# Will this change to a Trainium2 kernel pass its check?

The kernel runs 3 model parts in a row (tinystar, lstm, stablelm) on the 8 cores of one Trainium2 chip. It is written with Tile and Bass and kept as a source tree under src/, which a build step joins into one file. The check builds it, runs it in the instruction-level simulator with the race detector on, and compares the outputs with a reference. The source before the change passes.

## The change

~~~diff
--- a/src/duet.py
+++ b/src/duet.py
@@ -37,37 +37,43 @@
     def spread(self, s):
         n = heads.rotate(s, self.sl)
         heads.spread(s, self.arena, self.c, self.sl, n)
-    def warm(self, n):
-        return lambda s: cell.warm(s, self.arena, self.c, self.ls, n)
     def pieces(self):
         low, high = (0, 1), (2, 3)
         return (
-            (self.pump(1), self.second_drive, self.own_inputs(0), self.by_step(2), self.by_step(3), self.drive(1, low), self.turn(2), self.warm(4)),
-            (self.pump(1), self.own_inputs(1), self.drive(1, high), self.turn(4), self.warm(6)),
-            (self.pump(1), self.project(0), self.first_rows, self.by_step(4), self.turn(4), self.warm(6)),
-            (self.pump(1), self.by_step(5), self.own_inputs(2), self.drive(2, low), self.drive(2, high), self.statistics, self.turn(3), self.warm(4)),
-            (self.pump(1), self.turned, self.by_step(6), self.turn(4), self.warm(6)),
-            (self.pump(1), self.by_step(7), self.own_inputs(3), self.drive(3, low), self.drive(3, high), self.qkv(0), self.warm(4)),
-            (self.pump(1), self.qkv(1), self.project(1), self.turn(4), self.warm(4)),
-            (self.pump(1), self.spread, self.project(2), self.turn(4), self.warm(6)),
+            (self.pump(1), self.second_drive, self.own_inputs(0), self.by_step(2), self.by_step(3), self.drive(1, low), self.turn(1)),
+            (self.pump(1), self.own_inputs(1), self.drive(1, high), self.turn(3)),
+            (self.pump(1), self.project(0), self.first_rows, self.by_step(4), self.by_step(5), self.drive(2, low), self.turn(2)),
+            (self.pump(1), self.own_inputs(2), self.drive(2, high), self.statistics, self.by_step(6), self.by_step(7), self.turn(3)),
+            (self.pump(1), self.own_inputs(3), self.turned, self.drive(3, low), self.turn(2)),
+            (self.pump(1), self.drive(3, high), self.qkv(0)),
+            (self.pump(1), self.qkv(1), self.project(1), self.turn(1)),
+            (self.pump(1), self.qkv(2), self.project(2)),
         )
-    def run(self, x, send_outputs):
+    def sends(self):
+        ls, sl, gather = self.ls, self.sl, self.exchange.gather
+        inputs = lambda n: lambda: start.send_inputs(ls, self.exchange, n)
+        tokens = lambda n: lambda: self.outputs.tokens(self.exchange, ls, n)
+        rows = lambda i: lambda: self.outputs.rows(self.exchange, ls, i)
+        return ((inputs(4), inputs(5)), (inputs(6), inputs(7)), (lambda: gather(sl.x[:], ls.first[:]),), (tokens(0), tokens(1)),
+                (tokens(2), tokens(3), rows(0)), (tokens(4), tokens(5)), (tokens(6), tokens(7), rows(1)), (rows(2),))
+    def run(self, x, outputs):
+        self.outputs = outputs
         lanes, arena, c, ls, sl = self.lanes, self.arena, self.c, self.ls, self.sl
         start.turned(lanes, arena, c, ls, x, self.exchange)
         start.start_state(lanes, arena, c, ls)
         with Section(lanes, "wait") as s:
-            self.keys.turn(s, 4)
-        for n, pieces in enumerate(self.pieces()):
-            steps.run(lanes, arena, c, ls, n, self.exchange, pieces)
-            if n == 2:
-                self.exchange.gather(sl.x[:], ls.first[:])
+            self.keys.turn(s, 5)
+        for n, (pieces, sends) in enumerate(zip(self.pieces(), self.sends())):
+            steps.run(lanes, arena, c, ls, n, self.exchange, pieces, sends)
             if n == 3:
                 norm.power(lanes, c, sl)
         with Section(lanes, "last_rows") as s:
             self.stream.pump(s, len(self.stream.loads) - self.stream.sent)
             self.keys.turn(s, 32 - self.keys.next)
+            self.spread(s)
             self.project(3)(s)
-        send_outputs()
+        outputs.rows(self.exchange, ls, 3)
+        outputs.store(0)
         with Section(lanes, "decode") as s:
             d = attend.Decode(s, arena, c, sl)
             d.prepare()
--- a/src/lstm/cell.py
+++ b/src/lstm/cell.py
@@ -2,6 +2,10 @@
 from src.lstm.config import CELL, FORGET, FT, IN, KT, OUT, PER, PITCH, SEQS
 def gates_of(arena, i):
     return arena.bank(2 * (i % 2), 2)
+def fold(s, p):
+    both = p.w_in[:, 0:2, :]
+    s.dve.mark(s.lanes.nc.vector.tensor_tensor(both, both, p.w_in[:, FT:KT, :], Alu.add))
+    s.done(s.dve, p.w_in)
 def by_step(s, lane, p, i, t):
     src = p.xt[2 * i + t]
     view = src[:].rearrange("p r (f b) -> p f b r", f=FT)
@@ -14,8 +18,8 @@
     s.claim(s.pe, ("inputs", i), ("gates", i % 2))
     for q in quarters:
         out = gates[:, q * PITCH + steps[0] * SEQS:q * PITCH + (steps[-1] + 1) * SEQS]
-        for k in range(KT):
-            nc.tensor.matmul(out, lhsT=p.w_in[:, k, q * P:(q + 1) * P], rhs=p.xs[i][:, steps[0]:steps[-1] + 1, k % FT, :], start=i > 0 and q % 2 == 0 and k == 0, stop=False,
+        for k in range(FT):
+            nc.tensor.matmul(out, lhsT=p.w_in[:, k, q * P:(q + 1) * P], rhs=p.xs[i][:, steps[0]:steps[-1] + 1, k, :], start=i > 0 and q % 2 == 0 and k == 0, stop=False,
                              skip_group_check=True)
         last = nc.tensor.matmul(out, lhsT=p.b_in[:, q * P:(q + 1) * P], rhs=c.ones[:, 0:len(steps) * SEQS], start=False, stop=False,
                                 skip_group_check=True)
@@ -31,11 +35,6 @@
                 first = s.pe.mark(last)
     s.done(s.pe, p.w_back, arena.pairs[i % 2], at=s.pe.mark(last))
     return first, s.pe.n
-def warm(s, arena, c, p, n):
-    s.claim(s.pe, 7)
-    for _ in range(n):
-        last = s.lanes.nc.tensor.matmul(arena.bank(7), lhsT=c.ident[:], rhs=p.w_back[:, 0, :], start=True, stop=True)
-    s.done(s.pe, p.w_back, c.ident, arena.pairs[3], at=s.pe.mark(last))
 def advance(s, arena, p, i, t, ready):
     nc, gates = s.lanes.nc, gates_of(arena, i)
     view = gates.rearrange("p (q n) -> p q n", n=PITCH)[:, :, t * SEQS:(t + 1) * SEQS]
--- a/src/lstm/plan.py
+++ b/src/lstm/plan.py
@@ -15,7 +15,7 @@
         self.prod = act.take("ls_prod", [P, 2, SEQS], F32)
         self.xsend = act.take("ls_xsend", [P, STEPS, FT, PER], BF16)
         self.yt = act.take("ls_yt", [P, 2, SEQS], BF16)
-        self.y1 = act.take("ls_y1", [SEQS, STEPS, P], BF16)
+        self.y1 = [act.take(f"ls_y1{i}", [SEQS, 2, P], BF16) for i in range(4)]
         self.y0 = arena.region("act", skip=46080).take("y0", [P, FT * P], BF16)
         const = arena.region("const", skip=11 * 1024)
         self.w_own = const.take("ls_w_own", [P, KT, P], BF16)
--- a/src/lstm/project.py
+++ b/src/lstm/project.py
@@ -20,10 +20,10 @@
         last = nc.tensor.transpose(ps[:, t * P:(t + 1) * P], p.yt[:, t, :], c.ident[:])
     n = s.pe.mark(last)
     s.act.wait(s.pe, n)
-    s.give(bank, s.act, s.act.mark(nc.scalar.copy(p.y1[:, 2 * i:2 * i + 2, :].rearrange("p t u -> p (t u)"), ps)))
+    s.give(bank, s.act, s.act.mark(nc.scalar.copy(p.y1[i][:].rearrange("p t u -> p (t u)"), ps)))
     s.done(s.pe, p.w_own, p.state[i], p.yt, c.ident, arena.pairs[bank // 2])
     s.done(s.dve, p.yt, p.b_own, p.xown, arena.pairs[bank // 2])
-    s.done(s.act, p.y1, arena.pairs[bank // 2])
+    s.done(s.act, p.y1[i], arena.pairs[bank // 2])
 def first_rows(s, arena, c, p, bank):
     nc = s.lanes.nc
     ps = arena.bank16(bank)[:, 0:P]
--- a/src/lstm/start.py
+++ b/src/lstm/start.py
@@ -1,5 +1,6 @@
 from src.common.order import Section
 from src.common.types import P
+from src.lstm import cell
 from src.lstm.config import EARLY, FIRST_I, FT, KT, PER, SEQS
 def turned(lanes, arena, c, p, x, exchange):
     nc = lanes.nc
@@ -42,6 +43,7 @@
         s.act.wait(s.pe, n)
         s.act.mark(nc.scalar.copy(p.cell[0][:], ps[:, 0:SEQS]))
         s.act.mark(nc.scalar.copy(p.b_own[:], ps[:, SEQS:SEQS + 1]))
+        cell.fold(s, p)
         s.done(s.pe, *p.h0, p.c0, p.b_row, c.ident, arena.pairs[2])
         s.done(s.dve, p.h0t, arena.pairs[2])
         s.done(s.act, p.cell[0], p.b_own, arena.pairs[2])
--- a/src/lstm/steps.py
+++ b/src/lstm/steps.py
@@ -1,8 +1,6 @@
 from src.common.order import Section
 from src.lstm import cell
-from src.lstm.config import EARLY, STEPS
-from src.lstm.start import send_inputs
-def run(lanes, arena, c, p, n, exchange, pieces):
+def run(lanes, arena, c, p, n, exchange, pieces, after):
     i, t = divmod(n, 2)
     with Section(lanes, f"step{n}") as s:
         if n == 0:
@@ -22,6 +20,6 @@
         for piece in pieces:
             piece(s)
     exchange.gather(p.state[i][:, t], p.send[t][:])
-    if EARLY + n < STEPS:
-        send_inputs(p, exchange, EARLY + n)
+    for piece in after:
+        piece()
 
--- /dev/null
+++ b/src/outputs.py
@@ -0,0 +1,25 @@
+from src.common.types import BF16, P
+from src.lstm.config import SEQS, STEPS
+from src.tinystar.config import D
+PARTS = 8
+class Outputs:
+    def __init__(self, nc, outs):
+        self.nc, self.outs = nc, outs
+        self.y0 = nc.dram_tensor("y0all", [P, 8, D], BF16, addr_space="Shared")
+        self.y1 = [nc.dram_tensor(f"y1all{i}", [SEQS, 8, 2 * P], BF16, addr_space="Shared") for i in range(STEPS // 2)]
+    def buffers(self):
+        return [self.y0[:, :, :], *(t[:, :, :] for t in self.y1)]
+    def tokens(self, exchange, ls, n):
+        cols = slice(n * D // PARTS, (n + 1) * D // PARTS)
+        exchange.gather(self.y0[:, :, cols], ls.y0[:, cols])
+    def rows(self, exchange, ls, i):
+        exchange.gather(self.y1[i][:, :, :], ls.y1[i][:].rearrange("b t u -> b (t u)"))
+    def store(self, n):
+        if n == 0:
+            self.nc.sync.dma_start(out=self.outs[0].rearrange("(i c) d -> i c d", c=8), in_=self.y0[:, :, :])
+        for i, t in enumerate(self.y1):
+            for k in range(2):
+                first = (2 * i + k) * SEQS
+                rows = self.outs[1][first:first + SEQS, :].rearrange("b (r u) -> b r u", u=P)
+                self.nc.sync.dma_start(out=rows, in_=t[:, :, k * P:(k + 1) * P])
+
--- a/src/schedule.py
+++ b/src/schedule.py
@@ -3,40 +3,40 @@
 from src.common.exchange import Exchange
 from src.common.order import Lanes, Section
 from src.common.stream import Stream
-from src.common.types import BF16, P
 from src.duet import Duet
+from src.outputs import PARTS, Outputs
 from src.lstm import load as lstm_load
-from src.lstm.config import SEQS, STEPS
+from src.lstm.config import STEPS
 from src.lstm.plan import Plan as LstmPlan
 from src.stablelm import load as stablelm_load
 from src.stablelm.keys import Keys
 from src.stablelm.plan import Plan as StablelmPlan
 from src.tinystar import layers as tinystar
 from src.tinystar import load as tinystar_load
-from src.tinystar.config import D
 from src.tinystar.plan import Plan as TinystarPlan
-SENDS = 2 + STEPS + STEPS + 1 + 2 + 2 + 1
+SENDS = 2 + STEPS + STEPS + 1 + PARTS + STEPS // 2 + 2 + 1
 def all_loads(ins, c, ts, ls, sl):
     first, second = tinystar_load.loads(ins, ts, 0), tinystar_load.loads(ins, ts, 1)
-    keys = stablelm_load.cache(sl.keys, ins["stablelm_k_past"])
+    halves = stablelm_load.cache(sl.keys, ins["stablelm_k_past"], 2)
+    keys = [halves[i:i + 2] for i in range(0, len(halves), 2)]
     values = stablelm_load.cache(sl.values, ins["stablelm_v_past"], 2)
     w_q, w_k, w_v, w_o = stablelm_load.weights(ins, sl)
     slots = ts.slots.tensors
     w_back, w_in, h0a, h0b, c0, *rest = lstm_load.loads(ins, c, ls)
     start = [w_v.over(slots[6]), w_in.over(slots[0]), w_back.over(slots[1]), h0a.over(slots[0]), h0b.over(slots[1]), c0.over(slots[6]), *rest]
     wkv, w_q1, w_o1 = second[:3]
-    return [*first, *keys[:2], wkv, w_q1, w_o1, *second[3:9], w_q, w_k, *keys[2:4], *second[9:], *keys[4:7], *start, keys[7], *values, w_o]
+    return [*first, *keys[0], *keys[1], wkv, w_q1, w_o1, *second[3:9], w_q, w_k, *keys[2], *keys[3], *second[9:], *keys[4], *start,
+            *(half for pair in keys[5:] for half in pair), *values, w_o]
 def run(tc, ins, outs):
     nc = tc.nc
     arena, lanes = Arena(nc), Lanes(tc)
     ts, ls, sl = TinystarPlan(arena), LstmPlan(arena), StablelmPlan(arena)
-    y0all = nc.dram_tensor("y0all", [P, 8, D], BF16, addr_space="Shared")
-    y1all = nc.dram_tensor("y1all", [SEQS, 8, STEPS * P], BF16, addr_space="Shared")
+    outputs = Outputs(nc, outs)
     c = Consts(lanes, arena)
     stream = Stream(lanes)
     stream.add(all_loads(ins, c, ts, ls, sl))
     keys = Keys(lanes, arena, c, sl)
-    buffers = [*(t[:] for t in (*ts.kvall, *ls.xt, *ls.state, sl.x, *sl.mixall, sl.y2all)), y0all[:, :, :], y1all[:, :, :]]
+    buffers = [*(t[:] for t in (*ts.kvall, *ls.xt, *ls.state, sl.x, *sl.mixall, sl.y2all)), *outputs.buffers()]
     vectors = lanes.dma("sl_vectors")
     with Exchange(tc, SENDS, buffers) as exchange:
         def between():
@@ -45,14 +45,7 @@
         def before_last():
             with Section(lanes, "sl_columns") as s:
                 stablelm_load.columns(s, arena, c, sl, 4)
-        tinystar.run(lanes, arena, c, ts, stream, exchange, ins, between, before_last)
-        def send_outputs():
-            exchange.gather(y0all[:, :, :], ls.y0[:])
-            exchange.gather(y1all[:, :, :], ls.y1[:].rearrange("b s u -> b (s u)"))
-            nc.sync.dma_start(out=outs[0].rearrange("(i c) d -> i c d", c=8), in_=y0all[:, :, :])
-            for n in range(STEPS):
-                rows = outs[1][n * SEQS:(n + 1) * SEQS, :].rearrange("b (r u) -> b r u", u=P)
-                nc.sync.dma_start(out=rows, in_=y1all[:, :, n * P:(n + 1) * P])
-        Duet(lanes, arena, c, ls, sl, keys, stream, exchange).run(ts.x, send_outputs)
+        tinystar.run(lanes, arena, c, ts, stream, exchange, ins, between, before_last, keys)
+        Duet(lanes, arena, c, ls, sl, keys, stream, exchange).run(ts.x, outputs)
     nc.sync.dma_start(out=outs[2][:, :], in_=sl.y2all[:].rearrange("b r n -> b (r n)"))
 
--- a/src/stablelm/heads.py
+++ b/src/stablelm/heads.py
@@ -20,21 +20,18 @@
         s.give(6 + h, lane)
         s.done(lane, p.ht, p.vec, arena.pairs[3])
     s.done(s.pe, p.xn, c.ident, arena.pairs[3])
-def project(s, arena, c, p, part):
+def project(s, arena, c, p, n):
     nc = s.lanes.nc
-    s.claim(s.pe, 6 + part)
-    for n in ((0, 1), (2,))[part]:
-        ps = arena.bank(6 + part)[:, n % 2 * OWN:(n % 2 + 1) * OWN]
-        for k in range(KT):
-            nc.tensor.matmul(ps, lhsT=p.ht[:, k, :], rhs=p.w[n][:, k, :], start=n != 1 and k == 0, stop=False, skip_group_check=True)
-        bias = p.bias[:, n * OWN:(n + 1) * OWN]
-        last = nc.tensor.matmul(ps, lhsT=c.ones[:, 0:P], rhs=bias, start=False, stop=True, skip_group_check=True)
-        s.done(s.pe, p.w[n], at=s.pe.mark(last))
-    lane, do = (s.dve, nc.vector.tensor_copy) if part else (s.act, nc.scalar.copy)
-    lane.wait(s.pe, s.pe.n)
-    cols = slice(0, 2 * OWN) if part == 0 else slice(2 * OWN, 3 * OWN)
-    s.give(6 + part, lane, lane.mark(do(p.qkv[:, cols], arena.bank(6 + part)[:, 0:cols.stop - cols.start])))
-    s.done(s.pe, p.ht, p.bias, c.ones, arena.pairs[3])
+    bank, cols = 6 + n % 2, slice(n * OWN, (n + 1) * OWN)
+    s.claim(s.pe, bank)
+    ps = arena.bank(bank)[:, 0:OWN]
+    for k in range(KT):
+        nc.tensor.matmul(ps, lhsT=p.ht[:, k, :], rhs=p.w[n][:, k, :], start=k == 0, stop=False)
+    k = s.pe.mark(nc.tensor.matmul(ps, lhsT=c.ones[:, 0:P], rhs=p.bias[:, cols], start=False, stop=True))
+    lane, do = (s.dve, nc.vector.tensor_copy) if n % 2 else (s.act, nc.scalar.copy)
+    lane.wait(s.pe, k)
+    s.give(bank, lane, lane.mark(do(p.qkv[:, cols], ps)))
+    s.done(s.pe, p.ht, p.w[n], p.bias, c.ones, arena.pairs[3])
     s.done(lane, p.qkv, arena.pairs[3])
 def rotate(s, p):
     nc = s.lanes.nc
--- a/src/stablelm/keys.py
+++ b/src/stablelm/keys.py
@@ -23,6 +23,7 @@
             k = s.pe.mark(last)
             lane.wait(s.pe, k)
             self.copied[q] = (lane, lane.mark((nc.scalar.copy if lane is s.act else nc.vector.tensor_copy)(block, ps)))
+            s.give(4 + q % 2, *self.copied[q])
             s.done(s.pe, tensor, self.c.ident, self.arena.pairs[2])
             s.done(lane, tensor, self.arena.pairs[2])
         self.next += n
--- a/src/tinystar/ffn.py
+++ b/src/tinystar/ffn.py
@@ -21,6 +21,7 @@
 def up(s, arena, p, l, weights, tiles):
     nc, groups = s.lanes.nc, []
     for g, bank in enumerate(UP_BANKS):
+        s.claim(s.pe, bank)
         if g >= 4:
             s.pe.wait(s.act, groups[g - 4])
         for i in range(4):
@@ -40,7 +41,7 @@
                                                 bias=p.vec[l][:, B_UP + t:B_UP + t + 1]))
         groups.append(n)
     return groups
-def run(lanes, arena, c, p, l, stream, loads):
+def run(lanes, arena, c, p, l, cached, stream, loads):
     pairs = arena.pairs
     with Section(lanes, f"out{l}") as s:
         w_o = p.slots.take()
@@ -52,6 +53,8 @@
         s.done(s.dve, pairs[1], *p.x)
     norm.power(lanes, c, p)
     with Section(lanes, f"ffn{l}") as s:
+        if l:
+            cached.turn(s, 3, (s.act,))
         tiles = normed(s, arena, c, p, l, G_M, B_M)
         s.done(s.dve, p.mv, p.xn)
         ups = [p.slots.take() for _ in range(4)]
--- a/src/tinystar/layers.py
+++ b/src/tinystar/layers.py
@@ -1,18 +1,18 @@
 from src.tinystar import attend, ffn, project, start
 from src.tinystar.config import E, LAYERS
-def run(lanes, arena, c, p, stream, exchange, ins, between, before_last):
+def run(lanes, arena, c, p, stream, exchange, ins, between, before_last, keys):
     gap, vectors = start.run(lanes, arena, c, p, stream, ins)
     for l in range(LAYERS):
-        project.run(lanes, arena, c, p, l)
+        project.run(lanes, arena, c, p, l, keys)
         exchange.gather(p.kvall[l][:], p.kv[:])
         if l == 0:
             start.later(lanes, arena, c, p, ins, gap, vectors)
-        attend.run(lanes, arena, c, p, l, stream, (7, 10)[l])
+        attend.run(lanes, arena, c, p, l, stream, (7, 12)[l])
         if l == 0:
             start.second_vectors(lanes, arena, c, p)
             lanes.nc.gpsimd.memset(p.qt[E:E + 1, :, :], 0.0)
             between()
         else:
             before_last()
-        ffn.run(lanes, arena, c, p, l, stream, ((1, 6), (1, 14))[l])
+        ffn.run(lanes, arena, c, p, l, keys, stream, ((1, 8), (1, 12))[l])
 
--- a/src/tinystar/project.py
+++ b/src/tinystar/project.py
@@ -32,6 +32,7 @@
     nc = s.lanes.nc
     for n in range(HEADS // 2):
         out = arena.bank(2 + n)[:, 0:P]
+        s.claim(s.pe, 2 + n)
         ready = chain(s, out, lambda k: w[:, k, n * P:(n + 1) * P], p, tiles)
         for half, lane in enumerate((s.act, s.dve)):
             h, rows = 2 * n + half, slice(half * E, (half + 1) * E)
@@ -47,9 +48,11 @@
     s.done(s.pe, p.ht, *arena.pairs[1:])
     s.done(s.dve, p.qt, p.vec[l])
     s.done(s.act, p.qt, p.vec[l])
-def run(lanes, arena, c, p, l):
+def run(lanes, arena, c, p, l, cached):
     norm.power(lanes, c, p)
     with Section(lanes, f"project{l}") as s:
+        if l:
+            cached.turn(s, 3, (s.act,))
         tiles = normed(s, arena, c, p, l, G_A, B_A)
         s.done(s.dve, p.mv, p.xn, *p.x)
         keys_values(s, arena, p, l, tiles)
~~~

## Review

The diff makes Keys.turn in src/stablelm/keys.py give PSUM banks 4 and 5 and calls it inside the tinystar sections project1 and ffn1. Which key tensors, banks and lanes does turn use, and what does it wait for before it writes?

~~~text
$ cat -n src/stablelm/keys.py | sed -n '1,40p'
1	from src.common.types import P
2	from src.stablelm.config import CHUNK
3	BLOCK = 4
4	class Keys:
5	    def __init__(self, lanes, arena, c, p):
6	        self.nc, self.arena, self.c, self.p = lanes.nc, arena, c, p
7	        self.next, self.section, self.copied = 0, None, {}
8	    def turn(self, s, n, lanes=None):
9	        if self.section is not s:
10	            self.section, self.copied = s, {}
11	        nc, lanes = self.nc, lanes or (s.dve, s.act)
12	        for q in range(self.next, self.next + n):
13	            at, ps = q * BLOCK % CHUNK, self.arena.bank16(4 + q % 2)
14	            tensor = self.p.keys[q * BLOCK // CHUNK]
15	            block = tensor[:, at:at + BLOCK, :].rearrange("p b n -> p (b n)")
16	            lane = lanes[q % len(lanes)]
17	            s.arrived(s.pe, tensor)
18	            s.claim(s.pe, 4 + q % 2)
19	            if q - 2 in self.copied:
20	                s.pe.wait(*self.copied[q - 2])
21	            for i in range(8):
22	                last = nc.tensor.transpose(ps[:, i * P:(i + 1) * P], block[:, i * P:(i + 1) * P], self.c.ident[:])
23	            k = s.pe.mark(last)
24	            lane.wait(s.pe, k)
25	            self.copied[q] = (lane, lane.mark((nc.scalar.copy if lane is s.act else nc.vector.tensor_copy)(block, ps)))
26	            s.done(s.pe, tensor, self.c.ident, self.arena.pairs[2])
27	            s.done(lane, tensor, self.arena.pairs[2])
28	        self.next += n
~~~

Turn transposes in bank 4 + q % 2, copies back in place, waits on arrived, claim and the copy of q - 2, and now gives the bank with its own copy of q. What do claim, give, arrived and done do inside a Section?

~~~text
$ cat -n src/common/order.py | sed -n '1,80p'
1	class Lane:
2	    def __init__(self, engine, sem):
3	        self.engine, self.sem, self.n, self.seen = engine, sem, 0, {}
4	    def mark(self, inst, by=1):
5	        inst.then_inc(self.sem, by)
6	        self.n += by
7	        return self.n
8	    def wait(self, other, n):
9	        if n > self.seen.get(other, 0):
10	            self.engine.wait_ge(other.sem, n)
11	            self.seen[other] = n
12	    def wait_self(self):
13	        self.wait(self, self.n)
14	class Lanes:
15	    def __init__(self, tc):
16	        nc = tc.nc
17	        self.tc, self.nc = tc, nc
18	        self.pe = Lane(nc.tensor, tc.alloc_semaphore("lane_pe"))
19	        self.act = Lane(nc.scalar, tc.alloc_semaphore("lane_act"))
20	        self.dve = Lane(nc.vector, tc.alloc_semaphore("lane_dve"))
21	        self.pool = Lane(nc.gpsimd, tc.alloc_semaphore("lane_pool"))
22	        self.sp = Lane(nc.sync, None)
23	        self.dmas = []
24	    def dma(self, name):
25	        lane = Lane(None, self.tc.alloc_semaphore(name))
26	        self.dmas.append(lane)
27	        return lane
28	class Section:
29	    def __init__(self, lanes, name):
30	        self.lanes, self.name, self.keys, self.credits, self.arrivals = lanes, name, {}, {}, {}
31	        self.pe, self.act, self.dve, self.pool, self.sp = lanes.pe, lanes.act, lanes.dve, lanes.pool, lanes.sp
32	    def _all(self):
33	        return [self.pe, self.act, self.dve, self.pool, self.sp, *self.lanes.dmas]
34	    def __enter__(self):
35	        for lane in self._all():
36	            lane.n, lane.seen = 0, {}
37	        self.guard = self.lanes.tc.tile_critical(name=self.name, done=self.keys)
38	        self.guard.__enter__()
39	        return self
40	    def done(self, lane, *tensors, at=None):
41	        self.keys.setdefault((lane.sem, lane.n if at is None else at), []).extend(t[:] for t in tensors)
42	    def give(self, what, lane, n=None):
43	        self.credits.setdefault(what, []).append((lane, lane.n if n is None else n))
44	    def claim(self, lane, *what):
45	        for one in what:
46	            for other, n in self.credits.pop(one, ()):
47	                lane.wait(other, n)
48	    def arrived(self, lane, tensor):
49	        for dma, n in self.arrivals.get(tensor.name, ()):
50	            lane.wait(dma, n)
51	    def load(self, lane, out, in_, *tensors, engine=None):
52	        n = lane.mark((engine or self.lanes.nc.sync).dma_start(out=out, in_=in_), 16)
53	        if tensors:
54	            self.done(lane, *tensors)
55	        return n
56	    def __exit__(self, *args):
57	        if args[0] is None:
58	            for lane in self._all():
59	                if lane.n:
60	                    self.keys.setdefault((lane.sem, lane.n), [])
61	        return self.guard.__exit__(*args)
~~~

Credits are popped at claim, live for one Section, and claim waits for just the given banks; lane counts restart per section. In project1 the three key blocks now stand before normed, keys_values and the query loop. Which banks do these use, and does each writer in banks 4 and 5 claim them?

~~~text
$ cat -n src/tinystar/project.py | sed -n '1,68p'
1	from src.common import norm
2	from src.common.order import Section
3	from src.common.types import P, Act, Alu
4	from src.tinystar.config import B_A, B_KV, B_Q, D, E, G_A, HALF, HEADS, KT, PER, ROWS, SCALE
5	def normed(s, arena, c, p, l, gain, bias):
6	    vec = p.vec[l]
7	    ready = norm.centre(s, p.xn[:, 0:HALF], p.x[0][:], p)
8	    ready = norm.centre(s, p.xn[:, HALF:D], p.x[1][:], p)
9	    tiles = []
10	    for h, lane in enumerate((s.dve, s.act)):
11	        ps = arena.bank16(6 + h)
12	        n = norm.turn(s, c, 6 + h, ps, [p.xn[:, k::KT] for k in range(3 * h, 3 * h + 3)], ready)
13	        lane.wait(s.pe, n)
14	        for i in range(3):
15	            k = 3 * h + i
16	            out = norm.scale(s, lane, p.ht[:, k, :], ps[:, i * P:(i + 1) * P], vec[:, gain + k:gain + k + 1], vec[:, bias + k:bias + k + 1])
17	            tiles.append((lane, out))
18	    return tiles
19	def chain(s, out, weights, p, tiles):
20	    for k in range(KT):
21	        s.pe.wait(*tiles[k])
22	        last = s.lanes.nc.tensor.matmul(out, lhsT=weights(k), rhs=p.ht[:, k, :], start=k == 0, stop=k == KT - 1)
23	    return s.pe.mark(last)
24	def keys_values(s, arena, p, l, tiles):
25	    out = arena.bank(0)[:, 0:P]
26	    n = chain(s, out, lambda k: p.wkv[l][:, k, :], p, tiles)
27	    s.dve.wait(s.pe, n)
28	    s.dve.mark(s.lanes.nc.vector.tensor_scalar(p.kv[:], out, p.vec[l][:, B_KV:B_KV + 1], None, Alu.add))
29	    s.done(s.dve, p.kv, arena.pairs[0])
30	    s.done(s.pe, p.wkv[l], arena.pairs[0])
31	def queries(s, arena, p, l, w, tiles):
32	    nc = s.lanes.nc
33	    for n in range(HEADS // 2):
34	        out = arena.bank(2 + n)[:, 0:P]
35	        ready = chain(s, out, lambda k: w[:, k, n * P:(n + 1) * P], p, tiles)
36	        for half, lane in enumerate((s.act, s.dve)):
37	            h, rows = 2 * n + half, slice(half * E, (half + 1) * E)
38	            dst = p.qt[0:E, h // PER, :].rearrange("p (m h i) -> p m h i", h=PER, i=ROWS)[:, :, h % PER, :]
39	            src, bias = out[rows].rearrange("p (m i) -> p m i", i=ROWS), p.vec[l][rows, B_Q + h:B_Q + h + 1]
40	            lane.wait(s.pe, ready)
41	            if half:
42	                lane.mark(nc.vector.tensor_scalar(dst, src, SCALE, bias, Alu.mult, Alu.add))
43	            else:
44	                lane.mark(nc.scalar.activation(dst, src, Act.Identity, bias=bias, scale=SCALE))
45	            s.done(lane, arena.pairs[1 + n // 2])
46	    p.slots.free(s, w)
47	    s.done(s.pe, p.ht, *arena.pairs[1:])
48	    s.done(s.dve, p.qt, p.vec[l])
49	    s.done(s.act, p.qt, p.vec[l])
50	def run(lanes, arena, c, p, l):
51	    norm.power(lanes, c, p)
52	    with Section(lanes, f"project{l}") as s:
53	        tiles = normed(s, arena, c, p, l, G_A, B_A)
54	        s.done(s.dve, p.mv, p.xn, *p.x)
55	        keys_values(s, arena, p, l, tiles)
56	        s.done(s.pe, p.xn, c.ident)
57	        queries(s, arena, p, l, p.slots.take(), tiles)
58	        s.done(s.dve, p.ht, p.rstd)
59	        s.done(s.act, p.ht)
~~~

In section ffn1 three more key blocks now stand before normed, and up claims each bank of UP_BANKS. Which banks do up, normed and the down projection in ffn.py write, and where do they wait for the bank's last reader?

~~~text
$ cat -n src/tinystar/ffn.py | sed -n '1,80p'
1	from src.common import norm
2	from src.common.order import Section
3	from src.common.types import P, Act, Alu
4	from src.tinystar.config import B_M, B_UP, D, EPS, FFN, G_M, HALF, KT
5	from src.tinystar.project import normed
6	UP_BANKS = (4, 5, 0, 1, 4, 5)
7	def residual(s, arena, c, p, l, lhs, weights, row, ready):
8	    nc, n = s.lanes.nc, 6 * len(weights)
9	    for h in range(2):
10	        cols, out = slice(h * HALF, (h + 1) * HALF), arena.bank(2 + h)[:, 0:HALF]
11	        for k in range(n):
12	            ready(k)
13	            s.arrived(s.pe, weights[k // 6])
14	            nc.tensor.matmul(out, lhsT=lhs[:, k, :], rhs=weights[k // 6][:, k % 6, cols], start=k == 0, stop=False)
15	        bias = p.rows[l][:, row + cols.start:row + cols.stop]
16	        m = s.pe.mark(nc.tensor.matmul(out, lhsT=c.ones[:, 0:P], rhs=bias, start=False, stop=True))
17	        s.dve.wait(s.pe, m)
18	        s.dve.mark(nc.vector.tensor_tensor(p.x[h][:], p.x[h][:], out, Alu.add))
19	        s.dve.wait_self()
20	        s.dve.mark(nc.vector.bn_stats(p.st[:, h, :], p.x[h][:]))
21	def up(s, arena, p, l, weights, tiles):
22	    nc, groups = s.lanes.nc, []
23	    for g, bank in enumerate(UP_BANKS):
24	        if g >= 4:
25	            s.pe.wait(s.act, groups[g - 4])
26	        for i in range(4):
27	            t = 4 * g + i
28	            w = weights[t // 6][:, :, t % 6::6]
29	            for k in range(KT):
30	                s.pe.wait(*tiles[k])
31	                last = nc.tensor.matmul(arena.bank(bank)[:, i * P:(i + 1) * P], lhsT=w[:, k, :], rhs=p.ht[:, k, :], start=k == 0, stop=k == KT - 1)
32	            if i == 3 or t % 6 == 5:
33	                n = s.pe.mark(last)
34	            if t % 6 == 5:
35	                p.slots.free(s, weights[t // 6])
36	        s.act.wait(s.pe, n)
37	        for i in range(4):
38	            t = 4 * g + i
39	            n = s.act.mark(nc.scalar.activation(p.hid[:, t, :], arena.bank(bank)[:, i * P:(i + 1) * P], Act.Gelu_apprx_tanh,
40	                                                bias=p.vec[l][:, B_UP + t:B_UP + t + 1]))
41	        groups.append(n)
42	    return groups
43	def run(lanes, arena, c, p, l, stream, loads):
44	    pairs = arena.pairs
45	    with Section(lanes, f"out{l}") as s:
46	        w_o = p.slots.take()
47	        residual(s, arena, c, p, l, p.mix, [w_o], 0, lambda k: None)
48	        p.slots.free(s, w_o)
49	        stream.pump(s, loads[0])
50	        norm.finish_stats(s, p, EPS)
51	        s.done(s.pe, p.mix, p.rows[l], c.ones, pairs[1])
52	        s.done(s.dve, pairs[1], *p.x)
53	    norm.power(lanes, c, p)
54	    with Section(lanes, f"ffn{l}") as s:
55	        tiles = normed(s, arena, c, p, l, G_M, B_M)
56	        s.done(s.dve, p.mv, p.xn)
57	        ups = [p.slots.take() for _ in range(4)]
58	        groups = up(s, arena, p, l, ups, tiles)
59	        s.done(s.pe, p.ht, p.xn, pairs[0], pairs[2], pairs[3])
60	        s.done(s.act, p.ht, p.hid, p.vec[l], pairs[0], pairs[2], pairs[3])
61	        stream.pump(s, loads[1])
62	        downs = [p.slots.take() for _ in range(4)]
63	        residual(s, arena, c, p, l, p.hid, downs, D, lambda k: s.pe.wait(s.act, groups[k // 4]))
64	        p.slots.free(s, *downs)
65	        s.done(s.pe, p.hid, p.rows[l], pairs[1], c.ident, c.ones)
66	        norm.finish_stats(s, p, EPS)
67	        s.done(s.dve, p.ht, p.vec[l], pairs[1], pairs[3], *p.x)
~~~

Queries and up claim banks 4 and 5 before writing, and turn gives each with its copy, so the given credits order those writes after the key copies; queries and up give no credit for banks 4 and 5, and turn stands before them in its section; blocks 0 to 2 and 3 to 5 touch key tensors q*4//CHUNK. The key loads are split in halves in schedule.py. How does Stream.pump send loads, which lane counts them, and does arrived see loads of the same section?

~~~text
$ cat -n src/common/stream.py | sed -n '1,70p'
1	RING = 10
2	class Load:
3	    def __init__(self, tensor, *copies):
4	        self.tensor, self.copies, self.names = tensor, copies, [tensor.name]
5	    def over(self, *tensors):
6	        self.names += [t.name for t in tensors]
7	        return self
8	class Slots:
9	    def __init__(self, tensors):
10	        self.tensors, self.put, self.got = tensors, 0, 0
11	    def free(self, s, *tensors):
12	        s.done(s.pe, *tensors)
13	        for t in tensors:
14	            s.give(t.name, s.pe)
15	    def load(self, view):
16	        self.put += 1
17	        t = self.tensors[(self.put - 1) % len(self.tensors)]
18	        return Load(t, (t[:], view))
19	    def halves(self, low, high):
20	        load = self.load(low)
21	        half = load.tensor.shape[0] // 2
22	        return Load(load.tensor, (load.tensor[0:half], low), (load.tensor[half:], high))
23	    def take(self):
24	        self.got += 1
25	        return self.tensors[(self.got - 1) % len(self.tensors)]
26	class Stream:
27	    def __init__(self, lanes):
28	        self.lanes = lanes
29	        self.rings = [lanes.dma(f"ring{i}") for i in range(RING)]
30	        self.loads, self.sent = [], 0
31	    def add(self, loads):
32	        self.loads += loads
33	    def pump(self, s, n=1):
34	        for load in self.loads[self.sent:self.sent + n]:
35	            lane = self.rings[self.sent % RING]
36	            s.sp.wait(lane, lane.n)
37	            s.claim(s.sp, *load.names)
38	            for out, in_ in load.copies:
39	                s.load(lane, out, in_)
40	            s.done(lane, load.tensor)
41	            s.arrivals.setdefault(load.tensor.name, []).append((lane, lane.n))
42	            self.sent += 1
~~~

The number of loads sent before a turn depends on the pump counts and on the load lists. Where is pump called, and where are the size constant LAYERS and the tiles declared?

~~~text
$ grep -rnE 'pump\(|def (cache|weights|loads|slots|take|free)\b|^(CHUNK|EARLY|FIRST_I|HEADS|LAYERS|KT|FT|STEPS|SEQS|PER|PITCH|OWN|BLOCK|LAST|D|E|CACHE|CTX)\b|LS_LOADS|skip=|\.region\(|\.take\(' src
src/duet.py:12:    def pump(self, n):
src/duet.py:13:        return lambda s: self.stream.pump(s, n)
src/duet.py:45:            (self.pump(1), self.second_drive, self.own_inputs(0), self.by_step(2), self.by_step(3), self.drive(1, low), self.turn(2), self.warm(4)),
src/duet.py:46:            (self.pump(1), self.own_inputs(1), self.drive(1, high), self.turn(4), self.warm(6)),
src/duet.py:47:            (self.pump(1), self.project(0), self.first_rows, self.by_step(4), self.turn(4), self.warm(6)),
src/duet.py:48:            (self.pump(1), self.by_step(5), self.own_inputs(2), self.drive(2, low), self.drive(2, high), self.statistics, self.turn(3), self.warm(4)),
src/duet.py:49:            (self.pump(1), self.turned, self.by_step(6), self.turn(4), self.warm(6)),
src/duet.py:50:            (self.pump(1), self.by_step(7), self.own_inputs(3), self.drive(3, low), self.drive(3, high), self.qkv(0), self.warm(4)),
src/duet.py:51:            (self.pump(1), self.qkv(1), self.project(1), self.turn(4), self.warm(4)),
src/duet.py:52:            (self.pump(1), self.spread, self.project(2), self.turn(4), self.warm(6)),
src/duet.py:67:            self.stream.pump(s, len(self.stream.loads) - self.stream.sent)
src/duet.py:88:                    d.take(g)
src/tinystar/config.py:1:LAYERS = 2
src/tinystar/config.py:3:KT = D // 128
src/tinystar/start.py:33:    gap = arena.region("act", skip=36 * 1024).take("gap", [P, 2 * P], F32)
src/tinystar/start.py:39:        stream.pump(s, 2)
src/tinystar/project.py:57:        queries(s, arena, p, l, p.slots.take(), tiles)
src/tinystar/plan.py:6:        act = arena.region("act")
src/tinystar/plan.py:7:        self.x = [act.take(f"ts_x{h}", [P, D // 2], F32) for h in range(2)]
src/tinystar/plan.py:8:        self.kvall = [act.take("ts_kvall0", [P, 8, P], BF16)]
src/tinystar/plan.py:9:        self.wkv = [act.take("ts_wkv0", [P, KT, P], BF16)]
src/tinystar/plan.py:10:        act = arena.region("act", skip=12 * 1024)
src/tinystar/plan.py:11:        self.kvall.append(act.take("ts_kvall1", [P, 8, P], BF16))
src/tinystar/plan.py:12:        self.wkv.append(act.take("ts_wkv1", [P, KT, P], BF16))
src/tinystar/plan.py:13:        self.xn = act.take("ts_xn", [P, D], BF16)
src/tinystar/plan.py:14:        self.ht = act.take("ts_ht", [P, KT, P], BF16)
src/tinystar/plan.py:15:        self.qt = act.take("ts_qt", [P, GROUPS, 512], BF16)
src/tinystar/plan.py:16:        self.kt = act.take("ts_kt", [P, JT, P], BF16)
src/tinystar/plan.py:17:        self.kv = act.take("ts_kv", [P, P], BF16)
src/tinystar/plan.py:18:        self.vrow = act.take("ts_vrow", [P, JT, P], BF16)
src/tinystar/plan.py:19:        self.vt = act.take("ts_vt", [P, JT, E], BF16)
src/tinystar/plan.py:20:        self.st = act.take("ts_st", [P, 2, 6], F32)
src/tinystar/plan.py:21:        self.mv = act.take("ts_mv", [P, 2], F32)
src/tinystar/plan.py:22:        self.rstd = act.take("ts_rstd", [P, 1], F32)
src/tinystar/plan.py:23:        self.top = act.take("ts_top", [P, 12], BF16)
src/tinystar/plan.py:24:        self.pt = [act.take(f"ts_pt{i}", [P, 512], BF16) for i in range(4)]
src/tinystar/plan.py:25:        self.ones = act.take("ts_ones", [P, E], BF16)
src/tinystar/plan.py:26:        self.inv = act.take("ts_inv", [P, 4], F32)
src/tinystar/plan.py:27:        self.diag = act.take("ts_diag", [P, 4, P], BF16)
src/tinystar/plan.py:28:        self.wide = act.take("ts_wide", [E, 512], F32)
(158 lines in all)
~~~

~~~text
$ grep -rnE 'warm|w_in|h0a|\.xt\b|y1|send_inputs|heads\.project|claim\(|give\(' src
src/duet.py:20:        return lambda s: s.give(("inputs", n // 2), s.dve, cell.by_step(s, s.dve, self.ls, n // 2, n % 2))
src/duet.py:36:        return lambda s: heads.project(s, self.arena, self.c, self.sl, part)
src/duet.py:40:    def warm(self, n):
src/duet.py:41:        return lambda s: cell.warm(s, self.arena, self.c, self.ls, n)
src/duet.py:45:            (self.pump(1), self.second_drive, self.own_inputs(0), self.by_step(2), self.by_step(3), self.drive(1, low), self.turn(2), self.warm(4)),
src/duet.py:46:            (self.pump(1), self.own_inputs(1), self.drive(1, high), self.turn(4), self.warm(6)),
src/duet.py:47:            (self.pump(1), self.project(0), self.first_rows, self.by_step(4), self.turn(4), self.warm(6)),
src/duet.py:48:            (self.pump(1), self.by_step(5), self.own_inputs(2), self.drive(2, low), self.drive(2, high), self.statistics, self.turn(3), self.warm(4)),
src/duet.py:49:            (self.pump(1), self.turned, self.by_step(6), self.turn(4), self.warm(6)),
src/duet.py:50:            (self.pump(1), self.by_step(7), self.own_inputs(3), self.drive(3, low), self.drive(3, high), self.qkv(0), self.warm(4)),
src/duet.py:51:            (self.pump(1), self.qkv(1), self.project(1), self.turn(4), self.warm(4)),
src/duet.py:52:            (self.pump(1), self.spread, self.project(2), self.turn(4), self.warm(6)),
src/schedule.py:25:    w_back, w_in, h0a, h0b, c0, *rest = lstm_load.loads(ins, c, ls)
src/schedule.py:26:    start = [w_v.over(slots[6]), w_in.over(slots[0]), w_back.over(slots[1]), h0a.over(slots[0]), h0b.over(slots[1]), c0.over(slots[6]), *rest]
src/schedule.py:34:    y1all = nc.dram_tensor("y1all", [SEQS, 8, STEPS * P], BF16, addr_space="Shared")
src/schedule.py:39:    buffers = [*(t[:] for t in (*ts.kvall, *ls.xt, *ls.state, sl.x, *sl.mixall, sl.y2all)), y0all[:, :, :], y1all[:, :, :]]
src/schedule.py:51:            exchange.gather(y1all[:, :, :], ls.y1[:].rearrange("b s u -> b (s u)"))
src/schedule.py:55:                nc.sync.dma_start(out=rows, in_=y1all[:, :, n * P:(n + 1) * P])
src/common/norm.py:18:    s.claim(s.pe, bank)
src/common/stream.py:14:            s.give(t.name, s.pe)
src/common/stream.py:37:            s.claim(s.sp, *load.names)
src/common/order.py:42:    def give(self, what, lane, n=None):
src/common/order.py:44:    def claim(self, lane, *what):
src/lstm/start.py:27:        send_inputs(p, exchange, n)
src/lstm/start.py:28:def send_inputs(p, exchange, n):
src/lstm/start.py:29:    exchange.gather(p.xt[n][:], p.xsend[:, n].rearrange("p f b -> p (f b)"))
src/lstm/project.py:10:    s.claim(s.pe, bank)
src/lstm/project.py:23:    s.give(bank, s.act, s.act.mark(nc.scalar.copy(p.y1[:, 2 * i:2 * i + 2, :].rearrange("p t u -> p (t u)"), ps)))
src/lstm/project.py:26:    s.done(s.act, p.y1, arena.pairs[bank // 2])
src/lstm/project.py:30:    s.claim(s.pe, bank)
src/lstm/project.py:33:    s.give(bank, s.dve, s.dve.mark(nc.vector.tensor_copy(p.first[:], ps)))
src/lstm/cell.py:6:    src = p.xt[2 * i + t]
src/lstm/cell.py:14:    s.claim(s.pe, ("inputs", i), ("gates", i % 2))
src/lstm/cell.py:18:            nc.tensor.matmul(out, lhsT=p.w_in[:, k, q * P:(q + 1) * P], rhs=p.xs[i][:, steps[0]:steps[-1] + 1, k % FT, :], start=i > 0 and q % 2 == 0 and k == 0, stop=False,
src/lstm/cell.py:22:    s.done(s.pe, p.w_in, p.b_in, p.xs[i], c.ones, arena.pairs[i % 2], at=s.pe.mark(last))
src/lstm/cell.py:34:def warm(s, arena, c, p, n):
src/lstm/cell.py:35:    s.claim(s.pe, 7)
src/lstm/cell.py:46:    s.give(("gates", i % 2), s.act, tan)
src/lstm/plan.py:6:        self.xt = [early.take(f"ls_xt{n}", [P, 8, FT * PER], BF16) for n in range(STEPS)]
src/lstm/plan.py:18:        self.y1 = act.take("ls_y1", [SEQS, STEPS, P], BF16)
(53 lines in all)
~~~

Stream.pump claims the load's names and records arrivals per section. The load lists were not shown, and of the size constants just LAYERS and tinystar's KT were. What slot count does Plan in tinystar give, and what does start pump?

~~~text
$ grep -rnE '(Slots\(|slots|Load\(|halves\(|return \[|return Load|def loads|def cache|def weights|for .* in range|pump\(s|parts)|^(CHUNK|EARLY|FIRST_I|FT|KT|STEPS|D|FFN|TILES|HEADS|E) *=|^[A-Z_, ]+ = ' src/tinystar
src/tinystar/layers.py:5:    for l in range(LAYERS):
src/tinystar/config.py:1:LAYERS = 2
src/tinystar/config.py:2:TOKENS, D, HEADS, E, FFN = 1024, 768, 12, 64, 3072
src/tinystar/config.py:3:KT = D // 128
src/tinystar/config.py:4:EPS = 1e-5
src/tinystar/config.py:5:SCALE = 0.125
src/tinystar/config.py:6:NEG = -1e30
src/tinystar/config.py:7:JT = 8
src/tinystar/config.py:8:HALF = D // 2
src/tinystar/config.py:9:GROUPS, PER = 3, 4
src/tinystar/config.py:10:ROWS = 32
src/tinystar/config.py:11:G_A, B_A, G_M, B_M, B_UP, B_Q, B_KV = 0, 6, 12, 18, 24, 48, 60
src/tinystar/config.py:12:VECTORS = 61
src/tinystar/start.py:7:    for g in range(P // ROWS):
src/tinystar/start.py:22:    for j in range(2):
src/tinystar/start.py:36:    tokens, vectors = lanes.dma("tokens"), [lanes.dma(f"vectors{l}") for l in range(LAYERS)]
src/tinystar/start.py:39:        stream.pump(s, 2)
src/tinystar/start.py:42:        for h in range(2):
src/tinystar/project.py:12:        n = norm.turn(s, c, 6 + h, ps, [p.xn[:, k::KT] for k in range(3 * h, 3 * h + 3)], ready)
src/tinystar/project.py:14:        for i in range(3):
src/tinystar/project.py:20:    for k in range(KT):
src/tinystar/project.py:33:    for n in range(HEADS // 2):
src/tinystar/project.py:46:    p.slots.free(s, w)
src/tinystar/project.py:57:        queries(s, arena, p, l, p.slots.take(), tiles)
src/tinystar/plan.py:7:        self.x = [act.take(f"ts_x{h}", [P, D // 2], F32) for h in range(2)]
src/tinystar/plan.py:24:        self.pt = [act.take(f"ts_pt{i}", [P, 512], BF16) for i in range(4)]
src/tinystar/plan.py:36:        self.rows = [const.take(f"ts_rows{l}", [1, 2 * D], BF16) for l in range(LAYERS)]
src/tinystar/plan.py:37:        self.vrows = [const.take(f"ts_vrows{l}", [VECTORS - B_Q, P], BF16) for l in range(LAYERS)]
src/tinystar/plan.py:38:        self.vec16 = [const.take(f"ts_vec16{l}", [P, B_Q], BF16) for l in range(LAYERS)]
src/tinystar/plan.py:39:        self.vec = [const.take(f"ts_vec{l}", [P, VECTORS], F32) for l in range(LAYERS)]
src/tinystar/plan.py:41:        self.slots = Slots([ring.take(f"ts_w{i}", [P, 6, D], BF16) for i in range(7)])
src/tinystar/ffn.py:6:UP_BANKS = (4, 5, 0, 1, 4, 5)
src/tinystar/ffn.py:9:    for h in range(2):
src/tinystar/ffn.py:11:        for k in range(n):
src/tinystar/ffn.py:26:        for i in range(4):
src/tinystar/ffn.py:29:            for k in range(KT):
src/tinystar/ffn.py:35:                p.slots.free(s, weights[t // 6])
src/tinystar/ffn.py:37:        for i in range(4):
src/tinystar/ffn.py:46:        w_o = p.slots.take()
src/tinystar/ffn.py:48:        p.slots.free(s, w_o)
(65 lines in all)
~~~

The lines show 7 slots and start's pump of 2, not the list lengths; if first holds 11 loads, ffn1 now pumps 12, three of them before the start group, where 14 with four stood. What are FT and KT in lstm, and which lines give memory for its loads?

~~~text
$ grep -rnE '^[A-Z_, ]+ = |Load\(|return |region\(|ls_(w|b|h|c|x|y|s)|sections?\(|Section\(|arrived|\bgive\(' src/lstm
src/lstm/config.py:1:STEPS, SEQS, HID = 8, 96, 1024
src/lstm/config.py:2:KT = HID // 128
src/lstm/config.py:3:FT = 6
src/lstm/config.py:4:FIRST_I, PER = 32, 12
src/lstm/config.py:5:GATES = (0, 1, 3, 2)
src/lstm/config.py:6:IN, FORGET, OUT, CELL = range(4)
src/lstm/config.py:7:PITCH = 256
src/lstm/config.py:8:EARLY = 4
src/lstm/start.py:7:    with Section(lanes, "handover") as s:
src/lstm/start.py:32:    with Section(lanes, "start_state") as s:
src/lstm/project.py:23:    s.give(bank, s.act, s.act.mark(nc.scalar.copy(p.y1[:, 2 * i:2 * i + 2, :].rearrange("p t u -> p (t u)"), ps)))
src/lstm/project.py:33:    s.give(bank, s.dve, s.dve.mark(nc.vector.tensor_copy(p.first[:], ps)))
src/lstm/cell.py:4:    return arena.bank(2 * (i % 2), 2)
src/lstm/cell.py:11:    return n
src/lstm/cell.py:33:    return first, s.pe.n
src/lstm/cell.py:46:    s.give(("gates", i % 2), s.act, tan)
src/lstm/plan.py:5:        early = arena.region("act", skip=3072)
src/lstm/plan.py:6:        self.xt = [early.take(f"ls_xt{n}", [P, 8, FT * PER], BF16) for n in range(STEPS)]
src/lstm/plan.py:7:        act = arena.region("act", skip=12 * 1024)
src/lstm/plan.py:8:        self.state = [act.take(f"ls_state{i}", [P, 2, KT, SEQS], BF16) for i in range(4)]
src/lstm/plan.py:9:        self.h0t = act.take("ls_h0t", [P, KT, SEQS], BF16)
src/lstm/plan.py:10:        self.xs = [act.take(f"ls_xs{i}", [P, 2, FT, SEQS], BF16) for i in range(4)]
src/lstm/plan.py:11:        self.xown = act.take("ls_xown", [P, STEPS, SEQS], BF16)
src/lstm/plan.py:12:        self.send = [act.take(f"ls_send{i}", [P, SEQS], BF16) for i in range(2)]
src/lstm/plan.py:13:        self.cell = [act.take(f"ls_cell{i}", [P, SEQS], F32) for i in range(2)]
src/lstm/plan.py:16:        self.xsend = act.take("ls_xsend", [P, STEPS, FT, PER], BF16)
src/lstm/plan.py:17:        self.yt = act.take("ls_yt", [P, 2, SEQS], BF16)
src/lstm/plan.py:18:        self.y1 = act.take("ls_y1", [SEQS, STEPS, P], BF16)
src/lstm/plan.py:19:        self.y0 = arena.region("act", skip=46080).take("y0", [P, FT * P], BF16)
src/lstm/plan.py:20:        const = arena.region("const", skip=11 * 1024)
src/lstm/plan.py:21:        self.w_own = const.take("ls_w_own", [P, KT, P], BF16)
src/lstm/plan.py:22:        self.b_in = const.take("ls_b_in", [1, 4 * P], BF16)
src/lstm/plan.py:23:        self.b_own = const.take("ls_b_own", [P, 1], F32)
src/lstm/plan.py:24:        self.w_in = arena.region("ring").take("ls_w_in", [P, KT, 4 * P], BF16)
src/lstm/plan.py:25:        self.w_back = arena.region("ring", skip=9 * 1024).take("ls_w_back", [P, KT, 4 * P], BF16)
src/lstm/plan.py:26:        self.h0 = [arena.region("ring", skip=(8 + 9 * i) * 1024).take(f"ls_h0{i}", [SEQS, HID // 2], BF16) for i in range(2)]
src/lstm/plan.py:27:        late = arena.region("ring", skip=62 * 1024)
src/lstm/plan.py:28:        self.c0 = late.take("ls_c0", [SEQS, P], BF16)
src/lstm/plan.py:29:        self.b_row = late.take("ls_b_row", [1, P], BF16)
src/lstm/steps.py:7:    with Section(lanes, f"step{n}") as s:
(46 lines in all)
~~~

KT is 8 and FT 6, so fold adds slices 6:8 of w_in to 0:2, matching k % FT; EARLY is 4. Those lines did not show how many loads lstm returns. The diff moves spread into last_rows beside the remaining loads. Which tensors, banks and claims do heads.rotate and heads.spread use?

~~~text
$ cat -n src/stablelm/heads.py | sed -n '1,80p'
1	from src.common import norm
2	from src.common.types import P, Act, Alu, Axis
3	from src.stablelm.config import BATCH, E, EPS, GROUPS, HALF, HEADS, KT, OWN, PER, ROT
4	def halves(p):
5	    x = p.x[:].rearrange("b r n -> b (r n)")
6	    return [x[:, h * 512:(h + 1) * 512] for h in range(2)]
7	def statistics(s, p):
8	    norm.stats(s, halves(p), p, EPS)
9	    s.done(s.dve, p.x)
10	def turned(s, arena, c, p):
11	    ready = [norm.centre(s, p.xn[:, h * 512:(h + 1) * 512], x, p) for h, x in enumerate(halves(p))]
12	    s.done(s.dve, p.mv, p.rstd, p.xn, p.x)
13	    for h, lane in enumerate((s.dve, s.act)):
14	        ps = arena.bank16(6 + h)
15	        n = norm.turn(s, c, 6 + h, ps, [p.xn[:, k * P:(k + 1) * P] for k in range(4 * h, 4 * h + 4)], ready[h])
16	        lane.wait(s.pe, n)
17	        for k in (*range(4 * h, 4 * h + 4), *range(8 + 4 * h, 12 + 4 * h)):
18	            i = k % 4
19	            norm.scale(s, lane, p.ht[:, k, :], ps[:, i * P:(i + 1) * P], p.vec[:, k:k + 1], p.vec[:, KT + k:KT + k + 1])
20	        s.give(6 + h, lane)
21	        s.done(lane, p.ht, p.vec, arena.pairs[3])
22	    s.done(s.pe, p.xn, c.ident, arena.pairs[3])
23	def project(s, arena, c, p, part):
24	    nc = s.lanes.nc
25	    s.claim(s.pe, 6 + part)
26	    for n in ((0, 1), (2,))[part]:
27	        ps = arena.bank(6 + part)[:, n % 2 * OWN:(n % 2 + 1) * OWN]
28	        for k in range(KT):
29	            nc.tensor.matmul(ps, lhsT=p.ht[:, k, :], rhs=p.w[n][:, k, :], start=n != 1 and k == 0, stop=False, skip_group_check=True)
30	        bias = p.bias[:, n * OWN:(n + 1) * OWN]
31	        last = nc.tensor.matmul(ps, lhsT=c.ones[:, 0:P], rhs=bias, start=False, stop=True, skip_group_check=True)
32	        s.done(s.pe, p.w[n], at=s.pe.mark(last))
33	    lane, do = (s.dve, nc.vector.tensor_copy) if part else (s.act, nc.scalar.copy)
34	    lane.wait(s.pe, s.pe.n)
35	    cols = slice(0, 2 * OWN) if part == 0 else slice(2 * OWN, 3 * OWN)
36	    s.give(6 + part, lane, lane.mark(do(p.qkv[:, cols], arena.bank(6 + part)[:, 0:cols.stop - cols.start])))
37	    s.done(s.pe, p.ht, p.bias, c.ones, arena.pairs[3])
38	    s.done(lane, p.qkv, arena.pairs[3])
39	def rotate(s, p):
40	    nc = s.lanes.nc
41	    x = p.qkv[:, 0:2 * OWN].rearrange("p (h t r) -> p h t r", h=2 * HEADS, r=ROT)[:, :, 0:2, :]
42	    a, b = (p.rot[:, i, :].rearrange("p (h t r) -> p h t r", t=2, r=ROT) for i in range(2))
43	    s.dve.mark(nc.vector.tensor_tensor(a, x, p.cs[:, 0:2, :].unsqueeze(1).to_broadcast([P, 2 * HEADS, 2, ROT]), Alu.mult))
44	    for t in range(2):
45	        one = p.cs[:, 2 + t:3 + t, :].to_broadcast([P, 2 * HEADS, ROT])
46	        s.dve.mark(nc.vector.tensor_tensor(b[:, :, t, :], x[:, :, 1 - t, :], one, Alu.mult))
47	    s.dve.wait_self()
48	    n = s.dve.mark(nc.vector.tensor_tensor(x, a, b, Alu.add))
49	    s.dve.wait_self()
50	    q, k = p.qkv[:, 0:OWN], p.qkv[:, OWN:2 * OWN]
51	    s.dve.mark(nc.vector.tensor_tensor(k, q, k, Alu.mult))
52	    s.dve.wait_self()
53	    s.dve.mark(nc.vector.tensor_reduce(p.stat[:, 7, :], k.rearrange("p (h e) -> p h e", e=E), axis=Axis.X, op=Alu.add))
54	    s.act.wait(s.dve, n)
55	    for t in range(2):
56	        n = s.act.mark(nc.scalar.copy(p.qd[:, :, t * E:(t + 1) * E], q.rearrange("p (h e) -> p h e", e=E)))
57	    s.done(s.dve, p.qkv, p.rot, p.cs)
58	    s.done(s.act, p.qkv, p.qd)
59	    return n
60	def regroup(s, p, ps, values, out, picks, rows=slice(0, P)):
61	    nc, n = s.lanes.nc, rows.stop - rows.start
62	    spread = p.conv[:, picks, 0:n].rearrange("p (c j) -> p c j", j=PER)
63	    cols = n // PER
64	    first = rows.start // PER
65	    wide = values[:, first:first + cols].unsqueeze(2).to_broadcast([P, cols, PER])
66	    k = s.dve.mark(nc.vector.tensor_tensor(spread, wide, p.place[:].unsqueeze(1).to_broadcast([P, cols, PER]), Alu.mult))
67	    s.pe.wait(s.dve, k)
68	    k = s.pe.mark(nc.tensor.matmul(ps[rows, 0:GROUPS], lhsT=p.conv[:, picks, 0:n], rhs=p.quarter[:], start=True, stop=True))
69	    s.dve.wait(s.pe, k)
70	    k = s.dve.mark(nc.vector.tensor_copy(out[rows], ps[rows, 0:GROUPS]))
71	    s.done(s.pe, p.conv, p.quarter)
72	    s.done(s.dve, p.conv, p.place, p.stat)
73	    return k
74	def spread(s, arena, c, p, ready):
75	    nc = s.lanes.nc
76	    n = s.dve.mark(nc.vector.memset(p.qx[:], 0.0))
77	    s.pe.wait(s.act, ready)
78	    for u, (lane, do) in enumerate(((s.dve, nc.vector.tensor_copy), (s.act, nc.scalar.copy))):
79	        ps = arena.bank16(6 + u)
80	        s.claim(s.pe, 6 + u)
~~~

Rotate uses qkv, rot, cs, stat and qd, regroup uses conv, and spread starts with qx and claims banks 6 and 7; the listing stopped at line 80, inside spread. Which banks do project, first_rows and turned get from duet.py, and what does last_rows hold beside the pump?

~~~text
$ cat -n src/duet.py | sed -n '1,80p'
1	from src.common import norm
2	from src.common.order import Section
3	from src.lstm import cell, project, start, steps
4	from src.stablelm import attend, heads, load, output
5	class Duet:
6	    def __init__(self, lanes, arena, c, ls, sl, keys, stream, exchange):
7	        self.lanes, self.arena, self.c, self.ls, self.sl, self.stream, self.exchange = lanes, arena, c, ls, sl, stream, exchange
8	        self.keys = keys
9	        self.own = [lanes.dma(f"own{i}") for i in range(5)]
10	    def turn(self, n):
11	        return lambda s: self.keys.turn(s, n)
12	    def pump(self, n):
13	        return lambda s: self.stream.pump(s, n)
14	    def drive(self, i, quarters, step=(0, 1)):
15	        return lambda s: cell.drive(s, self.arena, self.c, self.ls, i, quarters, step)
16	    def second_drive(self, s):
17	        s.pe.wait(s.dve, 2)
18	        self.drive(0, range(4), (1,))(s)
19	    def by_step(self, n):
20	        return lambda s: s.give(("inputs", n // 2), s.dve, cell.by_step(s, s.dve, self.ls, n // 2, n % 2))
21	    def own_inputs(self, i):
22	        def piece(s):
23	            s.sp.wait(s.dve, s.dve.n)
24	            project.own_columns(s, self.c, self.ls, i, self.own[i])
25	        return piece
26	    def project(self, i):
27	        return lambda s: project.pair(s, self.arena, self.c, self.ls, i, 7)
28	    def first_rows(self, s):
29	        project.first_rows(s, self.arena, self.c, self.ls, 6)
30	    def statistics(self, s):
31	        heads.statistics(s, self.sl)
32	        load.own_input(s, self.c, self.sl, self.own[4])
33	    def turned(self, s):
34	        heads.turned(s, self.arena, self.c, self.sl)
35	    def qkv(self, part):
36	        return lambda s: heads.project(s, self.arena, self.c, self.sl, part)
37	    def spread(self, s):
38	        n = heads.rotate(s, self.sl)
39	        heads.spread(s, self.arena, self.c, self.sl, n)
40	    def warm(self, n):
41	        return lambda s: cell.warm(s, self.arena, self.c, self.ls, n)
42	    def pieces(self):
43	        low, high = (0, 1), (2, 3)
44	        return (
45	            (self.pump(1), self.second_drive, self.own_inputs(0), self.by_step(2), self.by_step(3), self.drive(1, low), self.turn(2), self.warm(4)),
46	            (self.pump(1), self.own_inputs(1), self.drive(1, high), self.turn(4), self.warm(6)),
47	            (self.pump(1), self.project(0), self.first_rows, self.by_step(4), self.turn(4), self.warm(6)),
48	            (self.pump(1), self.by_step(5), self.own_inputs(2), self.drive(2, low), self.drive(2, high), self.statistics, self.turn(3), self.warm(4)),
49	            (self.pump(1), self.turned, self.by_step(6), self.turn(4), self.warm(6)),
50	            (self.pump(1), self.by_step(7), self.own_inputs(3), self.drive(3, low), self.drive(3, high), self.qkv(0), self.warm(4)),
51	            (self.pump(1), self.qkv(1), self.project(1), self.turn(4), self.warm(4)),
52	            (self.pump(1), self.spread, self.project(2), self.turn(4), self.warm(6)),
53	        )
54	    def run(self, x, send_outputs):
55	        lanes, arena, c, ls, sl = self.lanes, self.arena, self.c, self.ls, self.sl
56	        start.turned(lanes, arena, c, ls, x, self.exchange)
57	        start.start_state(lanes, arena, c, ls)
58	        with Section(lanes, "wait") as s:
59	            self.keys.turn(s, 4)
60	        for n, pieces in enumerate(self.pieces()):
61	            steps.run(lanes, arena, c, ls, n, self.exchange, pieces)
62	            if n == 2:
63	                self.exchange.gather(sl.x[:], ls.first[:])
64	            if n == 3:
65	                norm.power(lanes, c, sl)
66	        with Section(lanes, "last_rows") as s:
67	            self.stream.pump(s, len(self.stream.loads) - self.stream.sent)
68	            self.keys.turn(s, 32 - self.keys.next)
69	            self.project(3)(s)
70	        send_outputs()
71	        with Section(lanes, "decode") as s:
72	            d = attend.Decode(s, arena, c, sl)
73	            d.prepare()
74	            for g in range(4):
75	                d.scores(g)
76	            for g in range(4):
77	                d.rows(g)
78	                d.top(g)
79	                if g:
80	                    d.spread(g - 1)
~~~

Duet.py gives bank 7 to project, 6 to first_rows, and pumps the remaining loads at the head of last_rows, now ahead of spread. Which regions and offsets hold the sl tensors, which operands does gather take, and how many loads does the lstm list hold?

~~~text
$ grep -rnE '"sl_|Load\(p\.|Load\(c\.|Load\(t|= arena\.region\("?(ring|const|keys|cache|values|slots)|def gather|def region|self\.buffers|assert|\[P, 8, T' src
src/tinystar/plan.py:31:        const = arena.region("const", skip=2048)
src/tinystar/plan.py:34:        assert act.at <= late.at
src/tinystar/plan.py:40:        ring = arena.region("ring")
src/tinystar/load.py:10:    return Load(p.wkv[l], (p.wkv[l][:, :, 0:E], view("tinystar_w_k")), (p.wkv[l][:, :, E:P], view("tinystar_w_v")))
src/schedule.py:40:    vectors = lanes.dma("sl_vectors")
src/schedule.py:43:            with Section(lanes, "sl_small") as s:
src/schedule.py:46:            with Section(lanes, "sl_columns") as s:
src/common/arena.py:21:        assert self.at <= self.end, f"{name} ends {self.at - self.end} bytes behind region {self.name}"
src/common/arena.py:31:    def region(self, name, skip=0):
src/common/stream.py:18:        return Load(t, (t[:], view))
src/common/consts.py:7:        region = arena.region("const")
src/common/consts.py:12:        scratch = arena.region("ring")
src/common/exchange.py:11:            assert self.used == len(self.cc.sems), f"{self.used} sends"
src/common/exchange.py:13:    def gather(self, every, mine, pattern="R p f -> S p R f"):
src/lstm/plan.py:20:        const = arena.region("const", skip=11 * 1024)
src/lstm/plan.py:24:        self.w_in = arena.region("ring").take("ls_w_in", [P, KT, 4 * P], BF16)
src/lstm/plan.py:25:        self.w_back = arena.region("ring", skip=9 * 1024).take("ls_w_back", [P, KT, 4 * P], BF16)
src/lstm/plan.py:27:        late = arena.region("ring", skip=62 * 1024)
src/lstm/load.py:12:    b_in = Load(p.b_in, *((p.b_in[:, q * P:(q + 1) * P], bias[:, g, bass.ds(c.pid, 1), :].rearrange("o c u -> o (c u)")) for q, g in enumerate(GATES)))
src/lstm/load.py:16:    h0 = [Load(t, (t[:], ins["lstm_h0"][:, i * HID // 2:(i + 1) * HID // 2])) for i, t in enumerate(p.h0)]
src/lstm/load.py:17:    return [gate_columns(c.pid, p.w_back, ins["lstm_w_back"]), gate_columns(c.pid, p.w_in, ins["lstm_w_in"]), *h0, Load(p.c0, (p.c0[:], c0)),
src/lstm/load.py:18:            Load(p.b_row, (p.b_row[:], b_row)), b_in, Load(p.w_own, (p.w_own[:], w_own))]
src/build.py:87:            assert isinstance(n.ctx, ast.Load) and n.lineno == n.end_lineno, f"{at}: not supported"
src/stablelm/plan.py:7:        const = arena.region("const", skip=14 * KB + 512)
src/stablelm/plan.py:8:        self.rows = const.take("sl_rows", [2 * KT, P], BF16)
src/stablelm/plan.py:9:        self.vec = const.take("sl_vec", [P, 2 * KT], F32)
src/stablelm/plan.py:10:        self.bias = const.take("sl_bias", [1, 3 * OWN], BF16)
src/stablelm/plan.py:11:        self.cs16 = const.take("sl_cs16", [P, 4, ROT], BF16)
src/stablelm/plan.py:12:        self.cs = const.take("sl_cs", [P, 4, ROT], F32)
src/stablelm/plan.py:13:        self.stack = const.take("sl_stack", [P, OWN // HEADS], BF16)
src/stablelm/plan.py:14:        self.place = const.take("sl_place", [P, PER], F32)
src/stablelm/plan.py:15:        self.quarter = const.take("sl_quarter", [P, GROUPS], F32)
src/stablelm/plan.py:17:        self.w = [raw.take(f"sl_w{n}", [P, KT, OWN], BF16) for n in "qk"]
src/stablelm/plan.py:18:        self.w.append(arena.region("ring", skip=54 * KB).take("sl_wv", [P, KT, OWN], BF16))
src/stablelm/plan.py:19:        self.w_o = arena.region("ring", skip=9 * KB).take("sl_w_o", [P, KT, OWN], BF16)
src/stablelm/plan.py:20:        keys = arena.region("keys")
src/stablelm/plan.py:21:        self.keys = [keys.take(f"sl_k{i}", [P, CHUNK, RUN], BF16) for i in range(BATCH // CHUNK)]
src/stablelm/plan.py:22:        self.values = [arena.region(name, skip=skip).take(f"sl_v{i}", [P, CHUNK, RUN], BF16) for i, (name, skip) in enumerate(VALUES)]
src/stablelm/plan.py:24:        self.x = early.take("sl_x", [P, 8, P], BF16)
src/stablelm/plan.py:25:        self.xown = early.take("sl_xown", [P, OWN], BF16)
(65 lines in all)
~~~

The last lines show eight lstm loads, so start holds nine; gather takes every, mine and a pattern with a default. They did not show over() or the VALUES offsets. Open remain whether late loads in last_rows share bytes with spread's tiles, and how exact the bf16 fold is. Does the changed kernel pass the check?

## Verdict

1. Key turns enter project1 and ffn1, the input weights are folded, outputs leave in parts, spread moves to last_rows.
2. Banks 4 and 5: nothing in queries or up waited for a key copy before. Now keys.py gives each bank at its copy, and the added claims in project.py and ffn.py pop that credit (order.py:42-47). PE then waits for ACT. Closed.
3. Loads: ffn1 pumps 12: one down weight, two halves of keys[4], nine of start (lstm/load.py:17-18 lists eight, plus w_v), if tinystar lists eleven per layer, which is likely. Blocks 20 and 21 of step 4 need keys[5], sent in steps 0 and 1. Closed under that count.
4. Gate banks (cell.py:4): drive 2 writes banks 0 and 1 in steps 2 and 3, drive 3 writes banks 2 and 3 in steps 4 and 5, while the steps use the other pair. Closed.
5. Fold: KT 8, FT 6, so slices 6:8 onto 0:2 equals k % FT. The extra bf16 rounding is open, likely small.
6. SENDS adds 8 token parts and 4 row parts, which match sends() and run. Closed.
7. Weighs most: last_rows pumps values and w_o beside spread. w_o lies in ring; VALUES and the places of qkv, rot and conv were not read. Open, likely disjoint. Expected result: passes.

Forecast: passes.

## The check

~~~text
tile_stack_tinystar_lstm_stablelm.py: 33 modules, 1503 lines
Relative error of output 0 in the simulator: 4.693e-03
Relative error of output 1 in the simulator: 4.977e-03
Relative error of output 2 in the simulator: 6.113e-03
1 passed
~~~

## What the pass rests on

The check passed. With queries, keys_values waits on ACT tiles before banks 4 and 5; with up, group 0 writes bank 4 after waiting on tiles[0] from DVE. Does norm.centre, turn or scale make that DVE tile wait on ACT, which would make the claim in up redundant?

~~~text
$ cat -n src/common/norm.py | sed -n '1,60p'
1	from src.common.types import P, Act, Alu
2	def stats(s, chunks, p, eps):
3	    for i, x in enumerate(chunks):
4	        s.dve.mark(s.lanes.nc.vector.bn_stats(p.st[:, i, :], x))
5	    finish_stats(s, p, eps)
6	def finish_stats(s, p, eps):
7	    nc = s.lanes.nc
8	    s.dve.wait_self()
9	    s.dve.mark(nc.vector.bn_aggr(p.mv[:], p.st[:]))
10	    s.dve.wait_self()
11	    s.dve.mark(nc.vector.tensor_scalar(p.rstd[:], p.mv[:, 1:2], eps, None, Alu.add))
12	    s.done(s.dve, p.st, p.mv, p.rstd)
13	def power(lanes, c, p):
14	    lanes.nc.gpsimd.tensor_tensor(p.rstd[:], p.rstd[:], c.minus_half[:], Alu.pow)
15	def centre(s, out, x, p):
16	    return s.dve.mark(s.lanes.nc.vector.tensor_scalar(out, x, p.mv[:, 0:1], p.rstd[:, 0:1], Alu.subtract, Alu.mult))
17	def turn(s, c, bank, ps, tiles, ready):
18	    s.claim(s.pe, bank)
19	    s.pe.wait(s.dve, ready)
20	    for n, t in enumerate(tiles):
21	        last = s.lanes.nc.tensor.transpose(ps[:, n * P:(n + 1) * P], t, c.ident[:])
22	    return s.pe.mark(last)
23	def scale(s, lane, out, ps, gain, bias):
24	    nc = s.lanes.nc
25	    if lane is s.dve:
26	        return lane.mark(nc.vector.tensor_scalar(out, ps, gain, bias, Alu.mult, Alu.add))
27	    return lane.mark(nc.scalar.activation(out, ps, Act.Identity, bias=bias, scale=gain))
~~~

Norm.py shows centre and the DVE scale wait on no ACT count, so they add no order after ACT's copy of key block 4. PE's first matmul of group 0 in bank 4 then rests on the claim alone. Does the run report a data race when that claim in up is removed?

In ffn1 key block 4 is transposed into PSUM bank 4 and copied out by ACT; turn gives the bank at that copy, and the claim in up makes PE wait for it. Without the claim, PE begins group 0 in bank 4 after waiting on tiles[0], a DVE tile that follows PE transposes and DVE work, but not ACT's copy of block 4. Block 5 waits for the copy of block 3 only. PE's write and ACT's read of bank 4 then have no order, so the kernel should fail with a data race.

~~~diff
--- a/src/tinystar/ffn.py
+++ b/src/tinystar/ffn.py
@@ -21,7 +21,6 @@
 def up(s, arena, p, l, weights, tiles):
     nc, groups = s.lanes.nc, []
     for g, bank in enumerate(UP_BANKS):
-        s.claim(s.pe, bank)
         if g >= 4:
             s.pe.wait(s.act, groups[g - 4])
         for i in range(4):
~~~

Data race: the race detector should report a RaceCondition on PSUM bank 4 between a PE matmul of up in ffn1 and the ACT copy of key block 4.

~~~text
tile_stack_tinystar_lstm_stablelm.py: 33 modules, 1502 lines
E   concourse.bass_interp.WorkerRaceCondition: Worker process crashed during simulation: 1 (exit code 1), 2 (exit code 1), 3 (exit code 1), 4 (exit code 1), 5 (exit code 1), 6 (exit code 1), 7 (exit code 1), 8 (exit code 1)
E   Worker 1 raised bass_rust.PsumBankConflict: PSUM bank conflict (core 0): PE WRITE(banks45) and the earlier Activation READ(banks45) both use PSUM bank 4, partitions 0-31, and nothing orders them: the earlier instruction is Activation instruction #127 and engine PE is only synchronized with Activation instructions through #126. Two engines may not access one 2048-byte PSUM bank within the same 32-partition quadrant at the same time, reads included and whether or not their bytes overlap (here partitions 0-127 on Activation and 0-127 on PE): the bank is one single-ported RAM per partition and the hardware does not arbitrate. On trn2 the NEFF runs to completion and NRT reports TRAINIUM_NC_ERROR_TYPE_PSUM_COLLISION (NRT_EXEC_COMPLETED_WITH_ERR, code 1004), a colliding read can return corrupted data and a colliding Activation or DVE write is mostly dropped; measured for every pairing of a PE write, an Activation read or write and a DVE read or write in one block, clean across quadrants and across banks. Order the two with a semaphore wait, or put them on different banks. (neuron-cc's s
E   Prior Instruction I-1823 : ACT TensorCopy wait:S[ring3]>=32 out=[dt.bfloat16@timed_kernel/sl_k1_192_set:[[4096, 128], [1, 1024]]] in=[dt.bfloat16@banks45_set:[[2048, 128], [1, 1024]]]  update:S[lane_act]++1 layer=timed_kernel
E   Current Instruction I-1853 :  PE Matmult wait:S[ring8]>=32 out=[dt.float32@banks45_set:[[1024, 128], [1, 128]]] in=[dt.bfloat16@timed_kernel/ts_ht_101_set:[[768, 128], [1, 128]], dt.bfloat16@timed_kernel/ts_w5_136_set:[[4608, 128], [6, 128]]] start_tensor_calc=True stop_tensor_calc=False tile_size=(128, 128) tile_position=(0, 0)  layer=timed_kernel
E   Prior READ AP: PhysicalAccessPattern(ap=[[2048, 128], [1, 1024]], offset=0, dtype=dt.bfloat16, dynamic_ap_info=None, memref='banks45', memsetref='banks45_set', shape_register=None, bass_ap=None)
E   Current WRITE AP: PhysicalAccessPattern(ap=[[1024, 128], [1, 128]], offset=0, dtype=dt.float32, dynamic_ap_info=None, memref='banks45', memsetref='banks45_set', shape_register=None, bass_ap=None)
E   Prior Instruction Traceback:
E     File "test_sim_stack_tinystar_lstm_stablelm.py", line 1161, in test_tile_stack_tinystar_lstm_stablelm
E       _rtest()
E     File "test_sim_stack_tinystar_lstm_stablelm.py", line 867, in test_tile_stack_tinystar_lstm_stablelm
E       _ret = tile_stack_tinystar_lstm_stablelm_kernel(tc, ins, outs)
E     File "src/main.py:9, in tile_stack_tinystar_lstm_stablelm_kernel
E       schedule__run(tc, ins, outs)
E     File "src/schedule.py:48, in schedule__run
E       tinystar_layers__run(lanes, arena, c, ts, stream, exchange, ins, between, before_last, keys)
E     File "src/tinystar/layers.py:17, in tinystar_layers__run
E       tinystar_ffn__run(lanes, arena, c, p, l, keys, stream, ((1, 8), (1, 12))[l])
E     File "src/tinystar/ffn.py:56, in tinystar_ffn__run
E       cached.turn(s, 3, (s.act,))
E     File "src/stablelm/keys.py:25, in turn
E       self.copied[q] = (lane, lane.mark((nc.scalar.copy if lane is s.act else nc.vector.tensor_copy)(block, ps)))
E   Current Instruction Traceback:
E     File "test_sim_stack_tinystar_lstm_stablelm.py", line 1161, in test_tile_stack_tinystar_lstm_stablelm
E       _rtest()
E     File "test_sim_stack_tinystar_lstm_stablelm.py", line 867, in test_tile_stack_tinystar_lstm_stablelm
E       _ret = tile_stack_tinystar_lstm_stablelm_kernel(tc, ins, outs)
E     File "src/main.py:9, in tile_stack_tinystar_lstm_stablelm_kernel
E       schedule__run(tc, ins, outs)
E     File "src/schedule.py:48, in schedule__run
E       tinystar_layers__run(lanes, arena, c, ts, stream, exchange, ins, between, before_last, keys)
E     File "src/tinystar/layers.py:17, in tinystar_layers__run
E       tinystar_ffn__run(lanes, arena, c, p, l, keys, stream, ((1, 8), (1, 12))[l])
E     File "src/tinystar/ffn.py:60, in tinystar_ffn__run
E       groups = tinystar_ffn__up(s, arena, p, l, ups, tiles)
E     File "src/tinystar/ffn.py:31, in tinystar_ffn__up
E       last = nc.tensor.matmul(arena.bank(bank)[:, i * common_types__P:(i + 1) * common_types__P], lhsT=w[:, k, :], rhs=p.ht[:, k, :], start=k == 0, stop=k == tinystar_config__KT - 1)
E   (The other workers' errors are in this exception's `raised`, and on stderr.)
1 failed
~~~

## Why

In section ffn1, Keys.turn has ACT copy key block 4 out of PSUM bank 4 and gives the bank at that count of lane_act; the claim in up (src/tinystar/ffn.py) makes PE wait for that count before group 0 writes there. With only that claim removed, the passing kernel failed with PsumBankConflict between this ACT read, instruction #127, and PE's matmul in bank 4: PE was synchronized with ACT only through #126. The runs do not isolate the claim in queries, the fold, the load counts or the move of spread.

To carry away: in these runs a wait on a DVE tile that did not follow ACT's read of a PSUM bank left PE's next write there unordered, while a PE wait on the count of that read held.

Read before the verdict: src/stablelm/keys.py:1-40, src/common/order.py:1-80, src/tinystar/project.py:1-68, src/tinystar/ffn.py:1-80, src/common/stream.py:1-70, src/stablelm/heads.py:1-80, src/duet.py:1-80.
